# Will this change to a Trainium2 kernel pass its check?

The kernel runs 3 model parts in a row (loftr, citri, dsdec) on the 8 cores of one Trainium2 chip. It is written with Tile and Bass and kept as a source tree under src/, which a build step joins into one file. The check builds it, runs it in the instruction-level simulator with the race detector on, and compares the outputs with a reference. The source before the change passes.

## The change

~~~diff
--- a/src/citri/down.py
+++ b/src/citri/down.py
@@ -49,21 +49,22 @@
             nc.vector.tensor_scalar(a.psend[:, o, :], out, bias, None, OP.add).then_inc(k.dve, 1)
     late = sum(o >= 5 for o in blocks)
     return n._replace(pe=n.pe + len(blocks), act=n.act + len(blocks) - late, dve=n.dve + late)
+OWN = (6, 5)
 def own(k, n, blocks):
     for o in blocks:
-        out = k.a.f32(6 + o // 4)[:, o % 4 * 128:o % 4 * 128 + 128]
+        out = k.a.f32(OWN[o // 4])[:, o % 4 * 128:o % 4 * 128 + 128]
         product(k, out, ((block(k.a.wdown, i, o), k.a.hid2[:, i, 0, 0:128]) for i in range(8)), start=o % 4 == 0, stop=False, shared=True)
     return n
-def parts(k, n):
+def parts(k, n, h):
+    a = k.a
     k.nc.tensor.wait_ge(k.pair.parts, HALF)
-    for h in range(2):
-        k.nc.tensor.matmul(k.a.f32(6 + h), k.a.ident[:], k.a.precv[:, 4 * h:4 * h + 4, :], start=False, stop=True, skip_group_check=True).then_inc(k.pe, 1)
-    return n._replace(pe=n.pe + 2)
-def gated(k, n, h, pe):
+    k.nc.tensor.matmul(a.f32(OWN[h]), a.ident[:], a.precv[:, 4 * h:4 * h + 4, :], start=False, stop=True, skip_group_check=True).then_inc(k.pe, 1)
+    return n._replace(pe=n.pe + 1)
+def gated(k, n, blocks, pe):
     a = k.a
     k.nc.vector.wait_ge(k.pe, pe)
-    for o in range(4 * h, 4 * h + 4):
-        src = a.f32(6 + h)[:, o % 4 * 128:o % 4 * 128 + 128]
+    for o in blocks:
+        src = a.f32(OWN[o // 4])[:, o % 4 * 128:o % 4 * 128 + 128]
         k.nc.vector.scalar_tensor_tensor(a.y1T[:, o, :], src, a.gl[:, 2, o:o + 1], a.y0o[:, o % 4, :], OP.mult, OP.add).then_inc(k.dve, 1)
-    return n._replace(dve=n.dve + 4)
+    return n._replace(dve=n.dve + len(blocks))
 
--- a/src/citri/out.py
+++ b/src/citri/out.py
@@ -1,7 +1,7 @@
 def turn(k, n, dve, mark):
     nc, a = k.nc, k.a
+    nc.tensor.wait_ge(k.dve, dve)
     for b in range(8):
-        nc.tensor.wait_ge(k.dve, dve - 7 + max(b, 4))
         ins = nc.tensor.transpose(a.bf(6)[:, b * 128:b * 128 + 128], a.y1T[:, b, :], a.ident[:])
     ins.then_inc(k.pe, 1)
     nc.scalar.wait_ge(k.pe, n.pe + 1)
--- a/src/citri/plan.py
+++ b/src/citri/plan.py
@@ -3,6 +3,6 @@
     "ones10 vc2 diag wdown vr3 vc3 csb cs turn ub mu2 c2 c2q rs3 pat qs qpad whose "
 )
 PAIR = (
-    "brow pat y0o gb2 h3 h3p hid2 vc2 wup wdown wsq wuk ysb lat4 lat5 rot latT3 vc3 wq3 wkv wex "
+    "brow pat y0o gb2 h3 h3p hid2 vc2 wup wdown wsq wuk ysb latT3 vc3 wq3 wkv wex "
 )
 
--- a/src/common/kernel.py
+++ b/src/common/kernel.py
@@ -7,7 +7,7 @@
 RING = 8
 SMALL = "gains taps citri dsdec edge x0 x1 loftr keys values latent bdown"
 SECTIONS = "state dense pair gate attend project mlp final"
-MARKS = "taps begun norm3 state gate kvs qs mixs os hid3 pair y0 y0r y1r h3 parts rows1 y1 out0 out1 out2 out3"
+MARKS = "taps begun begun1 norm3 state gate kvs qs mixs os hid3 pair y0 y0r y1r h3 parts rows1 y1 out0 out1 out2 out3"
 ROWS = "y0 y1 fs"
 class Kernel:
     def __init__(self, tc, ins, outs):
--- a/src/dsdec/cache.py
+++ b/src/dsdec/cache.py
@@ -28,17 +28,16 @@
             copy(k.a.latT[first + i][:, 2 * h:2 * h + 2, :].rearrange("p c s -> p (c s)"), k.a.bf(pair[h])).then_inc(sem, 1)
     m = len(banks)
     return n._replace(act=n.act + (0 if alone else m), dve=n.dve + (len(halves) * m if alone else m))
-def latents(k, n, first, banks):
-    banks = [(x, y, (k.act, n.act + left), (k.dve, n.dve + left)) for x, y, left in banks]
+def latents(k, n, first, *banks):
     return copied(k, turned(k, n, first, banks), first, banks, n.pe)
-def rotary(k, n, banks):
+def rotary(k, n, i, bank, *free):
     nc, a = k.nc, k.a
     stream.wait(nc.tensor, k, ROT)
-    for i in range(3):
-        bank = a.bf(banks[i])
-        transposes.turn(k, banks[i], ((a.rot[:, 2 * i + b, j, :], b * 512 + j * 128) for b in range(2) for j in range(4))).then_inc(k.pe, 1)
-        engine, copy, sem = ((nc.scalar, nc.scalar.copy, k.act) if i == 1 else (nc.vector, nc.vector.tensor_copy, k.dve))
-        engine.wait_ge(k.pe, n.pe + i + 1)
-        copy(a.rotT[:, 2 * i:2 * i + 2, :].rearrange("p b s -> p (b s)"), bank[0:64, :]).then_inc(sem, 1)
-    return n._replace(pe=n.pe + 3, act=n.act + 1, dve=n.dve + 2)
+    for sem, value in free:
+        nc.tensor.wait_ge(sem, value)
+    transposes.turn(k, bank, ((a.rot[:, 2 * i + b, j, :], b * 512 + j * 128) for b in range(2) for j in range(4))).then_inc(k.pe, 1)
+    engine, copy, sem = ((nc.scalar, nc.scalar.copy, k.act) if i == 1 else (nc.vector, nc.vector.tensor_copy, k.dve))
+    engine.wait_ge(k.pe, n.pe + 1)
+    copy(a.rotT[:, 2 * i:2 * i + 2, :].rearrange("p b s -> p (b s)"), a.bf(bank)[0:64, :]).then_inc(sem, 1)
+    return n._replace(pe=n.pe + 1, act=n.act + (i == 1), dve=n.dve + (i != 1))
 
--- a/src/dsdec/latent.py
+++ b/src/dsdec/latent.py
@@ -15,11 +15,11 @@
     nc.vector.tensor_tensor(a.newg[:], lat, spread(a.vc3[:, VEC["g_c"]:VEC["g_c"] + 4], 2, 6), OP.mult).then_inc(k.dve, 1)
     nc.vector.tensor_copy(a.krt[:], a.bf(0)[0:64, 24:30]).then_inc(k.dve, 1)
     return n._replace(act=n.act + 1, dve=n.dve + 2)
-def sums(k, n):
+def sums(k, n, g):
     nc, a = k.nc, k.a
-    nc.tensor.wait_ge(k.act, n.act)
+    nc.tensor.wait_ge(k.act, g.act)
     product(k, a.f32(1)[:, 0:6], ((a.ones5[:], a.lsq[:, c * 6:c * 6 + 6]) for c in range(4))).then_inc(k.pe, 1)
-    nc.tensor.wait_ge(k.dve, n.dve)
+    nc.tensor.wait_ge(k.dve, g.dve)
     nc.tensor.matmul(a.f32(2)[0:64, 0:6], a.turn[:], a.krt[:], start=True, stop=True).then_inc(k.pe, 1)
     nc.scalar.wait_ge(k.pe, n.pe + 1)
     nc.scalar.activation(out=a.lrs[:], in_=a.f32(1)[:, 0:6], func=AF.Ln, bias=a.eps[:, 1:2]).then_inc(k.act, 1)
--- a/src/dsdec/load.py
+++ b/src/dsdec/load.py
@@ -13,12 +13,11 @@
     return stream.pieces((k.a.wq3[:], k.ins["dsdec_w_q"].rearrange("(b p) c -> p b c", p=128), ()))
 def latent(k):
     k.nc.sync.dma_start(out=k.a.wkv[:], in_=k.ins["dsdec_w_kv"].rearrange("(b p) c -> p b c", p=128)).then_inc(k.small.latent, 16)
-def second(k):
-    return [*(cache(k, b) for b in range(4, 6)), rotary(k)]
 def third(k):
-    return [*(values(k, b) for b in range(4)), (k.a.wo3[:], k.ins["dsdec_w_o"].rearrange("(b p) c -> p b c", p=128), ())]
+    return [*(cache(k, b) for b in range(4, 6)), rotary(k), *(values(k, b) for b in range(4))]
 def fourth(k):
-    return [*stream.pieces(columns_of(k, k.a.wgate, "gate")), *stream.pieces(columns_of(k, k.a.wupg, "up")), *down(k)]
+    o = k.a.wo3[:], k.ins["dsdec_w_o"].rearrange("(b p) c -> p b c", p=128), ()
+    return [o, *stream.pieces(columns_of(k, k.a.wgate, "gate")), *stream.pieces(columns_of(k, k.a.wupg, "up")), *down(k)]
 def down(k):
     w = k.ins["dsdec_w_down"].rearrange("(r i) c -> i r c", r=8)
     t = k.a.wdown3[:].rearrange("p (r o) c -> p r o c", o=3)
--- a/src/dsdec/plan.py
+++ b/src/dsdec/plan.py
@@ -1,10 +1,10 @@
 LAT, WUK, WQ, ROT, WUV, WO, WGATE, WUP, WDOWN = (2, 7, 14, 15, 24, 25), 22, 17, 26, 27, 31, 32, 36, 40
 GATE = (
-    "ident eps e2r sq sqb vc2 gl wex wuk x3f x3 x3q r3 r3c ones10 wq3 wkv qn qr turn wukT rot rotT lat4 lat5 latT4 latT5 wuv0 wuv1 wuv2 wuv3 wo3 wdown hid2 precv y0o y1T "
+    "ident eps e2r sq sqb vc2 gl wex wuk x3f x3 x3q r3 r3c ones10 wq3 wkv qn qr turn wukT rot rotT lat4 lat5 latT4 latT5 wuv0 wuv1 wuv2 wuv3 wdown hid2 "
 )
 ATTEND = (
-    "ones5 ident eps qall qpad kvall latn lsq newg lrs vc3 krt turn latT0 latT1 latT2 latT3 latT4 latT5 rotT newT P smx sown snew dg PT whose pn PTn lat0 lat1 lat2 lat3 lat4 lat5 ctxT wuv0 wuv1 wuv2 "
-    "wuv3 wgate wupg wdown3 fall "
+    "wdown hid2 precv gl y0o y1T ones5 ident eps qall qpad kvall latn lsq newg lrs vc3 krt turn latT0 latT1 latT2 latT3 latT4 latT5 rotT newT P smx sown snew dg PT whose pn PTn lat0 lat1 lat2 lat3 lat4 lat5 ctxT wuv0 wuv1 wuv2 "
+    "wuv3 wo3 wgate wupg wdown3 fall "
 )
 PROJECT = (
     "ones5 wo3 mixall "
--- a/src/dsdec/scores.py
+++ b/src/dsdec/scores.py
@@ -1,6 +1,6 @@
 from src.common.gemm import product
 from src.common.ops import AX, OP
-BANKS, NEW = (4, 6), 5
+BANKS, NEW = (4, 7), 3
 def pack(k, n):
     for h, (copy, sem) in enumerate(((k.nc.vector.tensor_copy, k.dve), (k.nc.scalar.copy, k.act))):
         src = k.a.qall[:].rearrange("p r (c h) b -> p h c b r", h=2)[:, h]
--- a/src/schedule.py
+++ b/src/schedule.py
@@ -126,7 +126,6 @@
         stream.behind(k, 1)
         stream.run(k, plan2.WSQ, [load2.squeeze(k), load3.keys(k), load2.excite(k)])
         load3.latent(k)
-        stream.run(k, plan3.LAT[4], load3.second(k))
         n = up.run(k, n, False, free=[before - 3 + b for b in range(4)], between=down.rows(k, n, before))
         n = cache.copied(k, n._replace(pe=n.pe + 1), 3, two, pe)
         n = gate.sums(k, n, k.mark.gate)
@@ -139,57 +138,59 @@
     return n
 def third(k, n):
     a = k.a
-    with section(k, "gate", "01234567", plan3.GATE, ("kvs", 1, "kvs"), ("qs", 2, "qs y1r")):
+    with section(k, "gate", "0123456", plan3.GATE, ("kvs", 1, "kvs"), ("qs", 2, "qs")):
         stream.behind(k, 2)
-        stream.run(k, plan3.WUV, load3.third(k))
+        stream.run(k, plan3.LAT[4], load3.third(k))
         t = cache.turn_keys(k, n, 5)
         n = gate.excite(k, t, lambda n: cache.copy_keys(k, n, 5, t.pe))
         n = down.own(k, n, range(4))
         n = gate.forward(k, n)
         n = q = query3.project(k, n)
         n = query3.absorb(k, n, q, k.mark.qs, k.mark.kvs)
-        n = w = down.parts(k, down.own(k, n, range(4, 8)))
-        n = down.gated(k, n, 0, w.pe - 1)
-        k.nc.tensor.wait_ge(k.mark.qs, 2)
-        k.nc.tensor.wait_ge(k.mark.kvs, 1)
-        n = cache.rotary(k, n, (1, 2, 3))
-        n = g = down.gated(k, n, 1, w.pe)
-        n = cache.latents(k, n, 4, ((4, 0, 0), (5, 1, 0)))
-        n = out2.turn(k, n, g.dve, k.mark.y1r)
+        n = r = cache.rotary(k, n, 0, 2)
+        n = cache.rotary(k, n, 1, 0, (k.act, q.act))
+        n = cache.latents(k, n, 4, (5, 1, (k.mark.qs, 2), (k.mark.qs, 2)))
+        n = cache.latents(k, n, 5, (3, 2, (k.mark.kvs, 1), (k.dve, r.dve)))
+        n = cache.rotary(k, n, 2, 4)
         close(k, n, "gate")
     return n
 def fourth(k, n):
-    with section(k, "attend", "01234567", plan3.ATTEND, ("mixs", 1, "mixs")):
+    with section(k, "attend", "01234567", plan3.ATTEND, ("mixs", 1, "mixs"), ("begun1", 1, "y1r")):
+        k.nc.gpsimd.nop().then_inc(k.mark.begun1, 1)
         stream.behind(k, 3)
-        stream.run(k, plan3.WGATE, load3.fourth(k))
+        stream.run(k, plan3.WO, load3.fourth(k))
         t = latent.turn(k, n)
         n = p = scores.pack(k, t)
         n = final.blank(k, n)
         n = vectors.pad(k, vectors.pad(k, n, k.a.wgate), k.a.wupg)
+        n = y = down.parts(k, down.own(k, n, range(4, 6)), 0)
+        n = down.gated(k, n, range(2), y.pe)
         n = g = latent.gains(k, n, t.pe)
+        n = down.gated(k, n, range(2, 4), y.pe)
         k.nc.tensor.wait_ge(k.act, p.act)
         k.nc.tensor.wait_ge(k.dve, p.dve)
         n = scores.past(k, n, 0, range(2))
-        n = key = latent.sums(k, n)
+        n = key = latent.sums(k, n, g)
         n = u = scores.past(k, n, 0, range(2, 5))
         n = weights.maximum(k, n, 0, u.pe)
         n = scores.new(k, n, key.dve)
         n = b = weights.bias(k, n, 0)
         n = e = weights.powers(k, n, 0, b.dve)
         n = v = scores.past(k, n, 1, range(5))
+        n = y = down.parts(k, down.own(k, n, range(6, 8)), 1)
         n = f = weights.factors(k, n, 0, e.act)
         n = c = weights.turn(k, n, 0, f.dve)
         n = weights.maximum(k, n, 1, v.pe)
         n = b = weights.bias(k, n, 1)
         n = x = latent.back(k, n, key.dve)
-        consts.warm(k, 7, 8)
+        n = y = down.gated(k, n, range(4, 8), y.pe)
         n = e = weights.powers(k, n, 1, b.dve)
+        n = out2.turn(k, n, y.dve, k.mark.y1r)
         n = context.context(k, n, 0, (0, 1), ((k.act, c.act), (k.dve, x.dve)))
         n = f = weights.factors(k, n, 1, e.act)
         n = c = weights.turn(k, n, 1, f.dve)
         n = context.context(k, n, 0, (2, 3), ())
         n = context.context(k, n, 1, range(4), ((k.dve, c.dve),))
-        consts.warm(k, 7, 4)
         n = context.copies(k, n, n.pe)
         n = context.mix(k, n, k.mark.mixs)
         consts.warm(k, 3, 24)
@@ -210,20 +211,20 @@
     n = third(k, n)
     query3.scatter(k)
     stream.release(k)
+    n = fourth(k, n)
     with solo(k, "rows1", k.y1[:, :], a.y1r[:]):
         rows.send(k, (out2.places(k, k.y1), k.far.y1, k.sent.y1, ((k.mark.y1r, 1),)))
         k.nc.gpsimd.nop().then_inc(k.mark.rows1, 1)
     k.tc.no_sync_barrier()
-    n = fourth(k, n)
-    with solo(k, "y0", k.y0[:, :], a.y0r[:]):
-        rows.landed(k, k.y0, k.far.y0, pieces[0], out.places(k, k.y0), k.own.y0, (k.mark.y0r, 1), k.mark.y0)
-    rows.store(k, k.y0[:, :], k.outs[0][:, :])
     oproj3.gather_mix(k)
     with section(k, "project", "34", plan3.PROJECT, ("os", 1, "os")):
         n = oproj3.oproj(k, n, k.mark.os)
         consts.warm(k, 3, 32)
         close(k, n, "project")
-    oproj3.gather_o(k)
+    with solo(k, "y0", k.y0[:, :], a.y0r[:]):
+        rows.landed(k, k.y0, k.far.y0, pieces[0], out.places(k, k.y0), k.own.y0, (k.mark.y0r, 1), k.mark.y0)
+    sent = oproj3.gather_o(k)
+    rows.store(k, k.y0[:, :], k.outs[0][:, :], sent)
     with section(k, "mlp", "2356", plan3.MLP, ("hid3", 1, "hid3")):
         consts.warm(k, 6, 16)
         n = mlp3.norm(k, n)
~~~

## Review

The change moves down.parts, down.gated, out2.turn and the load of wo3 from the gate section into the attend section, and adds the mark begun1. What does src/schedule.py order in the fourth section and the main body before the change, in lines 159 to 238?

~~~text
$ cat -n src/schedule.py | sed -n '159,238p'
159	        close(k, n, "gate")
160	    return n
161	def fourth(k, n):
162	    with section(k, "attend", "01234567", plan3.ATTEND, ("mixs", 1, "mixs")):
163	        stream.behind(k, 3)
164	        stream.run(k, plan3.WGATE, load3.fourth(k))
165	        t = latent.turn(k, n)
166	        n = p = scores.pack(k, t)
167	        n = final.blank(k, n)
168	        n = vectors.pad(k, vectors.pad(k, n, k.a.wgate), k.a.wupg)
169	        n = g = latent.gains(k, n, t.pe)
170	        k.nc.tensor.wait_ge(k.act, p.act)
171	        k.nc.tensor.wait_ge(k.dve, p.dve)
172	        n = scores.past(k, n, 0, range(2))
173	        n = key = latent.sums(k, n)
174	        n = u = scores.past(k, n, 0, range(2, 5))
175	        n = weights.maximum(k, n, 0, u.pe)
176	        n = scores.new(k, n, key.dve)
177	        n = b = weights.bias(k, n, 0)
178	        n = e = weights.powers(k, n, 0, b.dve)
179	        n = v = scores.past(k, n, 1, range(5))
180	        n = f = weights.factors(k, n, 0, e.act)
181	        n = c = weights.turn(k, n, 0, f.dve)
182	        n = weights.maximum(k, n, 1, v.pe)
183	        n = b = weights.bias(k, n, 1)
184	        n = x = latent.back(k, n, key.dve)
185	        consts.warm(k, 7, 8)
186	        n = e = weights.powers(k, n, 1, b.dve)
187	        n = context.context(k, n, 0, (0, 1), ((k.act, c.act), (k.dve, x.dve)))
188	        n = f = weights.factors(k, n, 1, e.act)
189	        n = c = weights.turn(k, n, 1, f.dve)
190	        n = context.context(k, n, 0, (2, 3), ())
191	        n = context.context(k, n, 1, range(4), ((k.dve, c.dve),))
192	        consts.warm(k, 7, 4)
193	        n = context.copies(k, n, n.pe)
194	        n = context.mix(k, n, k.mark.mixs)
195	        consts.warm(k, 3, 24)
196	        close(k, n, "attend")
197	    return n
198	def run(k):
199	    a = k.a
200	    pieces = [len(rows.sends(places[0])) for places in (out.places(k, k.y0), out2.places(k, k.y1))]
201	    n = first(k)
202	    state.gather(k)
203	    n, *two = second(k, n)
204	    pair.norm(k, lambda arm: rows.arm_sends(k, arm, out.places(k, k.y0), k.far.y0, k.sent.y0, ((k.mark.y0r, 1),)), k.y0[:, :], a.y0r[:])
205	    stream.release(k)
206	    n = half(k, n, *two)
207	    gate.gather(k)
208	    stream.release(k)
209	    pair.parts(k, n)
210	    n = third(k, n)
211	    query3.scatter(k)
212	    stream.release(k)
213	    with solo(k, "rows1", k.y1[:, :], a.y1r[:]):
214	        rows.send(k, (out2.places(k, k.y1), k.far.y1, k.sent.y1, ((k.mark.y1r, 1),)))
215	        k.nc.gpsimd.nop().then_inc(k.mark.rows1, 1)
216	    k.tc.no_sync_barrier()
217	    n = fourth(k, n)
218	    with solo(k, "y0", k.y0[:, :], a.y0r[:]):
219	        rows.landed(k, k.y0, k.far.y0, pieces[0], out.places(k, k.y0), k.own.y0, (k.mark.y0r, 1), k.mark.y0)
220	    rows.store(k, k.y0[:, :], k.outs[0][:, :])
221	    oproj3.gather_mix(k)
222	    with section(k, "project", "34", plan3.PROJECT, ("os", 1, "os")):
223	        n = oproj3.oproj(k, n, k.mark.os)
224	        consts.warm(k, 3, 32)
225	        close(k, n, "project")
226	    oproj3.gather_o(k)
227	    with section(k, "mlp", "2356", plan3.MLP, ("hid3", 1, "hid3")):
228	        consts.warm(k, 6, 16)
229	        n = mlp3.norm(k, n)
230	        n = mlp3.gate(k, n, k.mark.hid3)
231	        consts.warm(k, 6, 24)
232	        close(k, n, "mlp")
233	    with solo(k, "y1", k.y1[:, :], a.y1r[:]):
234	        rows.landed(k, k.y1, k.far.y1, pieces[1], out2.places(k, k.y1), k.own.y1, (k.mark.y1r, 1), k.mark.y1)
235	    sent = mlp3.gather_hidden(k)
236	    rows.store(k, k.y1[:, :], k.outs[1][:, :], sent)
237	    with section(k, "final", "01234", plan3.FINAL, *((f"out{q}", 1, f"y2r{q}") for q in range(4))):
238	        n = d = down3.down(k, n)
~~~

The shown lines of src/schedule.py do not place memory. Which files of src/ exist, so that the placement of tiles, banks and the stream of loads can be opened next?

~~~text
$ wc -l src/*
    1 src/NAME
  206 src/build.py
    8 src/citri/config.py
   41 src/citri/conv.py
   68 src/citri/down.py
   62 src/citri/gate.py
   24 src/citri/load.py
   27 src/citri/norm.py
   11 src/citri/out.py
   13 src/citri/pair.py
    7 src/citri/plan.py
   29 src/citri/up.py
  104 src/common/arena.py
   48 src/common/consts.py
   17 src/common/cores.py
   21 src/common/exchange.py
    9 src/common/gemm.py
   26 src/common/kernel.py
   39 src/common/norms.py
   10 src/common/ops.py
   38 src/common/rows.py
   10 src/common/sections.py
   25 src/common/softmax.py
   25 src/common/stream.py
    5 src/common/transposes.py
   43 src/dsdec/cache.py
    3 src/dsdec/config.py
   37 src/dsdec/context.py
   14 src/dsdec/down.py
   25 src/dsdec/final.py
   38 src/dsdec/latent.py
   25 src/dsdec/load.py
   45 src/dsdec/mlp.py
   16 src/dsdec/oproj.py
   17 src/dsdec/plan.py
   57 src/dsdec/query.py
   37 src/dsdec/scores.py
   49 src/dsdec/vectors.py
   24 src/dsdec/weights.py
    6 src/loftr/config.py
   71 src/loftr/kv.py
   34 src/loftr/load.py
   62 src/loftr/mlp.py
   44 src/loftr/norm.py
   26 src/loftr/oproj.py
   19 src/loftr/out.py
    7 src/loftr/plan.py
   45 src/loftr/query.py
   21 src/loftr/state.py
    9 src/main.py
  245 src/schedule.py
 1893 total
~~~

The load lists change in third and fourth of src/dsdec/load.py. How does src/common/stream.py number the loads, put them on queues and make engines wait for them?

~~~text
$ cat -n src/common/stream.py | sed -n '1,80p'
1	from src.common.kernel import RING
2	def run(k, first, loads):
3	    sp = k.nc.sync
4	    for i, (out, src, credits) in enumerate(loads, first):
5	        if i >= RING:
6	            sp.wait_ge(k.ring[i % RING], 16 * (i // RING))
7	        for sem, value in credits:
8	            sp.wait_ge(sem, value)
9	        sp.dma_start(out=out, in_=src).then_inc(k.ring[i % RING], 16)
10	PIECES = 4
11	def pieces(load):
12	    out, src, credits = load
13	    m = out.shape[1] // PIECES
14	    return [(out[:, i * m:i * m + m], src[:, i * m:i * m + m], () if i else credits) for i in range(PIECES)]
15	def landed(k, i):
16	    return k.ring[i % RING], 16 * (i // RING + 1)
17	def wait(engine, k, i, count=1):
18	    for j in range(count):
19	        engine.wait_ge(*landed(k, i + j))
20	def release(k):
21	    k.tc.no_sync_barrier()
22	    k.nc.gpsimd.nop().then_inc(k.go, 1)
23	    k.tc.no_sync_barrier()
24	def behind(k, i):
25	    k.nc.sync.wait_ge(k.go, i)
~~~

src/common/stream.py lines 2 to 9 wait on one ring slot per load from number 8 on, and third now starts at LAT[4]. Where does src/common/arena.py place the tiles, and which ones share bytes?

~~~text
$ cat -n src/common/arena.py | sed -n '1,80p'
1	from src.common.ops import BF, F32
2	BASE, END = 16640, 229344
3	BANKS = 8
4	def lay(base, *items):
5	    out = {}
6	    for name, shape, dtype in items:
7	        size = 4 if dtype == F32 else 2
8	        for n in shape[1:]:
9	            size *= n
10	        out[name] = (base, shape, dtype)
11	        base += -(-size // 32) * 32
12	    return out, base
13	CONST = [
14	    ("ident", [128, 128], BF), ("ones5", [128, 128], BF), ("ones10", [128, 128], BF), ("ones11", [128, 128], BF),
15	    ("e0", [128, 184], BF), ("edge", [128, 4], F32), ("eps", [128, 4], F32), ("brow", [128, 4, 512], BF),
16	    ("vr1", [8, 128], BF), ("vr1b", [20, 128], BF), ("vc1", [128, 28], F32), ("vr2", [88, 128], BF), ("vr2b", [57, 128], BF), ("vc2", [128, 145], F32),
17	    ("vr3", [36, 128], BF), ("vc3", [128, 36], F32), ("turn", [64, 64], BF),
18	    ("whose", [96, 2, 6], BF), ("cs", [64, 2], F32), ("csb", [64, 2], BF),
19	]
20	ACT1 = [
21	    ("x", [128, 2, 512], BF), ("xh", [128, 2, 512], BF), ("st1", [128, 2, 6], F32), ("mv1", [128, 2, 2], F32), ("rs1", [128, 2], F32),
22	    ("hT", [128, 4, 192], BF), ("neg", [128, 2, 512], F32), ("ek", [128, 2, 512], BF), ("kk", [128, 2, 512], BF), ("vv", [128, 2, 4, 129], BF),
23	    ("ssend", [128, 4, 65], BF), ("sall", [128, 8, 260], BF), ("sn", [128, 4, 128], BF), ("sd", [128, 4, 128], BF),
24	    ("qT", [128, 4, 184], BF), ("mixT", [128, 4, 184], BF), ("x1b", [128, 4, 184], BF), ("c1", [128, 4, 184], BF), ("c1q", [128, 4, 184], BF),
25	    ("mu1", [128, 184], F32), ("rs2", [128, 184], F32), ("h2", [128, 4, 185], BF), ("gb1", [128, 8], F32), ("hid1", [128, 8, 184], BF),
26	]
27	KEEP = [("y0c", [128, 4, 184], BF), ("y0o", [128, 4, 128], BF), ("y0r", [128, 2, 512], BF)]
28	ACT2 = [
29	    ("ub", [128, 8, 128], BF), ("c2", [128, 8, 128], BF), ("c2q", [128, 8, 128], BF), ("mu2", [128, 128], F32), ("rs3", [128, 128], F32),
30	    ("h3", [128, 8, 129], BF), ("gb2", [128, 8], F32), ("h3p", [128, 8, 129], BF),
31	    ("hid2", [128, 8, 2, 132], BF), ("pat", [128, 14], BF), ("precv", [128, 8, 128], BF), ("ysb", [128, 8], BF),
32	    ("e2s", [128, 121], BF), ("e2r", [128, 8, 121], BF), ("sq", [128, 4], F32), ("sqb", [128, 1], BF), ("gl", [128, 3, 8], F32),
33	    ("y1T", [128, 8, 128], BF), ("y1r", [128, 1024], BF),
34	]
35	ACT3 = [
36	    ("x3f", [128, 8, 48], F32), ("x3", [128, 8, 48], BF), ("x3q", [128, 8, 48], BF), ("r3", [128, 48], F32), ("r3c", [48, 1], F32),
37	    ("qn", [128, 2, 48], BF), ("qr", [64, 2, 48], BF), ("qs", [128, 8, 10, 6], BF), ("qall", [128, 8, 10, 6], BF), ("qpad", [128, 5, 6, 32], BF),
38	    ("kvs", [48, 72], BF), ("kvall", [6, 8, 72], BF), ("latn", [6, 512], BF), ("lsq", [128, 24], BF), ("newg", [128, 4, 6], F32), ("lrs", [128, 6], F32), ("krt", [64, 6], BF),
39	    ("newT", [128, 5, 6], BF), ("P", [96, 2, 512], BF), ("smx", [96, 2, 6], F32), ("sown", [96, 2, 3], F32), ("snew", [96, 2], F32), ("dg", [96, 2, 96], BF), ("PT", [128, 2, 4, 96], BF), ("pn", [96, 2, 6], BF), ("PTn", [6, 2, 96], BF), ("ctxT", [128, 4, 96], BF),
40	    ("y2T", [128, 16, 48], BF), *((f"y2r{q}", [48, 512], BF) for q in range(4)), ("rotT", [64, 6, 512], BF),
41	]
42	PSEND = [("psend", [128, 8, 128], BF)]
43	ACT3B = [
44	    ("mixs", [128, 16, 6], BF), ("mixall", [128, 8, 96], BF), ("os", [128, 2, 48], BF), ("oall", [128, 8, 96], BF),
45	    ("xn", [128, 16, 48], F32), ("xnq", [128, 16, 48], BF), ("xg2", [128, 16, 48], BF), ("r4", [128, 48], F32),
46	    ("gt", [128, 3, 48], F32), ("tt", [128, 3, 48], F32), ("ut", [128, 3, 48], F32), ("hid3", [128, 3, 48], BF), ("fs", [128, 96], BF),
47	]
48	W1 = [("wk", [128, 4, 512], BF), ("wv", [128, 4, 512], BF), ("wq", [128, 4, 512], BF), ("wo", [128, 4, 512], BF)]
49	W1B = [("wdown", [128, 8, 1024], BF)]
50	W1C = [("wupg", [128, 16, 384], BF)]
51	W2 = [("wmup", [128, 4, 1024], BF), ("wmdown", [128, 8, 512], BF)]
52	W2B = [(f"wuv{b}", [128, 2048], BF) for b in range(4)]
53	W3 = [("wup", [128, 8, 1024], BF)]
54	W3B = [("wgate", [128, 16, 384], BF), ("hidall", [128, 8, 144], BF), ("fall", [128, 8, 96], BF)]
55	W4 = [(f"latT{b}", [128, 4, 512], BF) for b in range(3)]
56	DIAG = [("diag", [128, 8, 11, 128], BF)]
57	DIAGB = [*((f"latT{b}", [128, 4, 512], BF) for b in range(3, 6)), ("wo3", [128, 16, 256], BF)]
58	LATE = [("wdown3", [128, 24, 256], BF)]
59	OWN = [("wq3", [128, 16, 384], BF), ("wsq", [128, 8, 128], BF), ("wex", [128, 1024], BF), *((f"lat{b}", [128, 4, 512], BF) for b in range(6)),
60	       ("rot", [128, 6, 4, 64], BF),
61	       ("wkv", [128, 16, 72], BF), ("wuk", [128, 4, 2, 128], BF), ("wukT", [128, 2, 512], BF)]
62	def plan():
63	    spots, marks = {}, {}
64	    def put(mark, base, items, room=None):
65	        got, end = lay(base, *items)
66	        assert room is None or end <= base + room, (mark, end - base, room)
67	        spots.update(got)
68	        marks[mark] = end
69	        return end
70	    a = put("const", BASE, CONST)
71	    b = max(put("act1", a, ACT1), put("act3", a, ACT3))
72	    c = put("keep", b, KEEP)
73	    d = put("act2", c, ACT2)
74	    put("psend", spots["c2"][0], PSEND, 2048)
75	    put("act3b", c, ACT3B, 12832)
76	    e = put("w1", d, W1)
77	    put("w1b", d, W1B, e - d)
78	    put("w1c", d, W1C, e - d)
79	    f = put("w2", e, W2)
80	    put("w2b", e, W2B, f - e)
~~~

The bank constants of src/dsdec/scores.py change from 4, 6 and 5 to 4, 7 and 3. Which banks do pack, past and new write?

~~~text
$ cat -n src/dsdec/scores.py | sed -n '1,37p'
1	from src.common.gemm import product
2	from src.common.ops import AX, OP
3	BANKS, NEW = (4, 6), 5
4	def pack(k, n):
5	    for h, (copy, sem) in enumerate(((k.nc.vector.tensor_copy, k.dve), (k.nc.scalar.copy, k.act))):
6	        src = k.a.qall[:].rearrange("p r (c h) b -> p h c b r", h=2)[:, h]
7	        copy(k.a.qpad[:].rearrange("p c b (r h) -> p h c b r", h=2)[:, h, :, :, 0:8], src).then_inc(sem, 1)
8	    return n._replace(act=n.act + 1, dve=n.dve + 1)
9	def span(k, t):
10	    return k.a.f32(BANKS[t])[0:96, :]
11	def new_span(k, t):
12	    return k.a.snew[:, t:t + 1]
13	def past(k, n, t, parts):
14	    nc, a = k.nc, k.a
15	    for c in parts:
16	        for i in range(3):
17	            b, p = 3 * t + i, 128 if c < 4 else 64
18	            keys = a.latT[b][:, c, :] if c < 4 else a.rotT[:, b, :]
19	            ins = nc.tensor.matmul(span(k, t)[32 * i:32 * i + 32], a.qpad[0:p, c, b, :], keys, start=c == 0, stop=c == 4)
20	    if parts[-1] == 4:
21	        ins.then_inc(k.pe, 1)
22	        n = n._replace(pe=n.pe + 1)
23	    return n
24	def new(k, n, keys):
25	    nc, a = k.nc, k.a
26	    nc.tensor.wait_ge(k.dve, keys)
27	    for t in range(2):
28	        s = slice(3 * t, 3 * t + 3)
29	        pieces = [(a.qpad[0:p, c, s, :].rearrange("p b r -> p (b r)"), a.newT[0:p, c, s]) for c, p in enumerate((128, 128, 128, 128, 64))]
30	        ins = product(k, a.f32(NEW)[0:96, s], pieces)
31	    ins.then_inc(k.pe, 1)
32	    nc.vector.wait_ge(k.pe, n.pe + 1)
33	    own = a.whose[:, 0, 0:3].unsqueeze(1).broadcast_to([96, 2, 3])
34	    nc.vector.tensor_tensor(a.sown[:], a.f32(NEW)[0:96, 0:6].rearrange("p (t i) -> p t i", t=2), own, OP.mult).then_inc(k.dve, 1)
35	    nc.vector.wait_ge(k.dve, n.dve + 1)
36	    nc.vector.tensor_reduce(a.snew[:], a.sown[:], AX.X, OP.add).then_inc(k.dve, 1)
37	    return n._replace(pe=n.pe + 1, dve=n.dve + 2)
~~~

The function sums in src/dsdec/latent.py now takes the counts of gains. Which counts do turn, gains, sums and back wait for, and on which banks?

~~~text
$ cat -n src/dsdec/latent.py | sed -n '1,38p'
1	from src.common.gemm import product
2	from src.common.ops import AF, OP, spread
3	from src.common import transposes
4	from src.dsdec.config import VEC
5	def turn(k, n):
6	    kv = k.a.kvall[:].rearrange("b r c -> b (r c)")
7	    transposes.turn(k, 0, ((kv[:, c * 128:min(c * 128 + 128, 576)], c * 6) for c in range(5))).then_inc(k.pe, 1)
8	    return n._replace(pe=n.pe + 1)
9	def gains(k, n, pe):
10	    nc, a = k.nc, k.a
11	    nc.scalar.wait_ge(k.pe, pe)
12	    nc.scalar.activation(out=a.lsq[:], in_=a.bf(0)[:, 0:24], func=AF.Square).then_inc(k.act, 1)
13	    nc.vector.wait_ge(k.act, n.act + 1)
14	    lat = a.bf(0)[:, 0:24].rearrange("p (c b) -> p c b", c=4)
15	    nc.vector.tensor_tensor(a.newg[:], lat, spread(a.vc3[:, VEC["g_c"]:VEC["g_c"] + 4], 2, 6), OP.mult).then_inc(k.dve, 1)
16	    nc.vector.tensor_copy(a.krt[:], a.bf(0)[0:64, 24:30]).then_inc(k.dve, 1)
17	    return n._replace(act=n.act + 1, dve=n.dve + 2)
18	def sums(k, n):
19	    nc, a = k.nc, k.a
20	    nc.tensor.wait_ge(k.act, n.act)
21	    product(k, a.f32(1)[:, 0:6], ((a.ones5[:], a.lsq[:, c * 6:c * 6 + 6]) for c in range(4))).then_inc(k.pe, 1)
22	    nc.tensor.wait_ge(k.dve, n.dve)
23	    nc.tensor.matmul(a.f32(2)[0:64, 0:6], a.turn[:], a.krt[:], start=True, stop=True).then_inc(k.pe, 1)
24	    nc.scalar.wait_ge(k.pe, n.pe + 1)
25	    nc.scalar.activation(out=a.lrs[:], in_=a.f32(1)[:, 0:6], func=AF.Ln, bias=a.eps[:, 1:2]).then_inc(k.act, 1)
26	    nc.scalar.wait_ge(k.act, n.act + 1)
27	    nc.scalar.activation(out=a.lrs[:], in_=a.lrs[:], func=AF.Exp, scale=-0.5).then_inc(k.act, 1)
28	    nc.vector.wait_ge(k.pe, n.pe + 2)
29	    nc.vector.tensor_copy(a.newT[0:64, 4, :], a.f32(2)[0:64, 0:6]).then_inc(k.dve, 1)
30	    nc.vector.wait_ge(k.act, n.act + 2)
31	    nc.vector.tensor_tensor(a.newT[:, 0:4, :], a.newg[:], spread(a.lrs[:], 1, 4), OP.mult).then_inc(k.dve, 1)
32	    return n._replace(pe=n.pe + 2, act=n.act + 2, dve=n.dve + 2)
33	def back(k, n, dve):
34	    k.nc.tensor.wait_ge(k.dve, dve)
35	    transposes.turn(k, 3, ((k.a.newT[:, c, :], c * 128) for c in range(4))).then_inc(k.pe, 1)
36	    k.nc.vector.wait_ge(k.pe, n.pe + 1)
37	    k.nc.vector.tensor_copy(k.a.latn[:], k.a.bf(3)[0:6, 0:512]).then_inc(k.dve, 1)
38	    return n._replace(pe=n.pe + 1, dve=n.dve + 1)
~~~

The functions own, parts and gated of src/citri/down.py change their banks from 6 and 7 to 6 and 5. Where are partial, begin and the earlier uses of these banks?

~~~text
$ cat -n src/citri/down.py | sed -n '1,68p'
1	from src.citri.config import NEXT, SUM, VEC
2	from src.citri.pair import HALF
3	from src.citri.plan import WDOWN
4	from src.common import stream
5	from src.common.gemm import block, product
6	from src.common.ops import AF, OP
7	W, BANK = 14, 5
8	def begin(k, n):
9	    a = k.a
10	    k.nc.gpsimd.memset(a.pat[:, 0:6], 1.0).then_inc(k.pool, 1)
11	    k.nc.gpsimd.memset(a.pat[:, 6:7], 128.0).then_inc(k.pool, 1)
12	    k.nc.gpsimd.memset(a.pat[:, 7:14], 0.0).then_inc(k.pool, 1)
13	    return n._replace(pool=n.pool + 3)
14	def bias(k):
15	    k.nc.sync.dma_start(out=k.a.brow[0:1, 0:2, :].rearrange("o i c -> o (i c)"), in_=k.ins["citri_b_down0"].rearrange("(o c) -> o c", o=1)).then_inc(k.small.bdown, 16)
16	def rows(k, n, act):
17	    nc, a = k.nc, k.a
18	    out = [a.f32(BANK)[:, o * W:o * W + W] for o in range(8)]
19	    def piece(i):
20	        nc.tensor.wait_ge(k.act, act + i + 1)
21	        for o in range(8):
22	            ins = nc.tensor.matmul(out[o], block(a.wdown, i, o), a.hid2[:, i, :, NEXT.start:SUM + 1:2], start=False, stop=i == 7, skip_group_check=True)
23	        return ins
24	    def between(o):
25	        if o == 0:
26	            stream.wait(nc.tensor, k, WDOWN)
27	            nc.tensor.wait_ge(k.small.bdown, 16)
28	            for i in range(8):
29	                nc.tensor.matmul(out[i], a.brow[:, i // 4, i % 4 * 128:i % 4 * 128 + 128], a.pat[:], start=i == 0, stop=False, skip_group_check=True)
30	        elif o > 1:
31	            piece(o - 2)
32	        if o == 7:
33	            piece(6)
34	            piece(7).then_inc(k.pe, 1)
35	    return between
36	def partial(k, n, blocks, act):
37	    nc, a = k.nc, k.a
38	    for i, o in enumerate(blocks):
39	        out = a.f32(o % 4)[:, 0:128]
40	        if o >= 4:
41	            nc.tensor.wait_ge(k.act, act + o - 3)
42	        product(k, out, ((block(a.wdown, i, o), a.hid2[:, i, 1, 0:128]) for i in range(8))).then_inc(k.pe, 1)
43	        at = VEC["b_down"] + o
44	        bias = a.vc2[:, at:at + 1]
45	        (nc.scalar if o < 5 else nc.vector).wait_ge(k.pe, n.pe + i + 1)
46	        if o < 5:
47	            nc.scalar.activation(out=a.psend[:, o, :], in_=out, func=AF.Identity, bias=bias).then_inc(k.act, 1)
48	        else:
49	            nc.vector.tensor_scalar(a.psend[:, o, :], out, bias, None, OP.add).then_inc(k.dve, 1)
50	    late = sum(o >= 5 for o in blocks)
51	    return n._replace(pe=n.pe + len(blocks), act=n.act + len(blocks) - late, dve=n.dve + late)
52	def own(k, n, blocks):
53	    for o in blocks:
54	        out = k.a.f32(6 + o // 4)[:, o % 4 * 128:o % 4 * 128 + 128]
55	        product(k, out, ((block(k.a.wdown, i, o), k.a.hid2[:, i, 0, 0:128]) for i in range(8)), start=o % 4 == 0, stop=False, shared=True)
56	    return n
57	def parts(k, n):
58	    k.nc.tensor.wait_ge(k.pair.parts, HALF)
59	    for h in range(2):
60	        k.nc.tensor.matmul(k.a.f32(6 + h), k.a.ident[:], k.a.precv[:, 4 * h:4 * h + 4, :], start=False, stop=True, skip_group_check=True).then_inc(k.pe, 1)
61	    return n._replace(pe=n.pe + 2)
62	def gated(k, n, h, pe):
63	    a = k.a
64	    k.nc.vector.wait_ge(k.pe, pe)
65	    for o in range(4 * h, 4 * h + 4):
66	        src = a.f32(6 + h)[:, o % 4 * 128:o % 4 * 128 + 128]
67	        k.nc.vector.scalar_tensor_tensor(a.y1T[:, o, :], src, a.gl[:, 2, o:o + 1], a.y0o[:, o % 4, :], OP.mult, OP.add).then_inc(k.dve, 1)
68	    return n._replace(dve=n.dve + 4)
~~~

The attend section uses weights between the new down.own and down.gated. Which banks and counts does turn of src/dsdec/weights.py use?

~~~text
$ cat -n src/dsdec/weights.py | sed -n '1,24p'
1	from src.common import softmax
2	from src.dsdec.config import SCALE
3	from src.dsdec.scores import span
4	def maximum(k, n, t, pe):
5	    return softmax.maximum(k, n, span(k, t), k.a.smx[:, t, :], pe)
6	def bias(k, n, t):
7	    return softmax.bias(k, n, k.a.snew[:, t:t + 1], k.a.smx[:, t, :], SCALE)
8	def powers(k, n, t, dve):
9	    return softmax.powers(k, n, span(k, t), k.a.P[:, t, :], k.a.snew[:, t:t + 1], k.a.smx[:, t, :], SCALE, dve)
10	def factors(k, n, t, act):
11	    a = k.a
12	    return softmax.factors(k, n, a.smx[:, t, :], act, (a.dg[:, t, :], a.ident[0:96, 0:96]), (a.pn[:, t, :], a.whose[:, t, :]))
13	def turn(k, n, t, dve):
14	    nc, a = k.nc, k.a
15	    bank = a.f32(2 + t)
16	    nc.tensor.wait_ge(k.dve, dve)
17	    for j in range(4):
18	        nc.tensor.matmul(bank[:, j * 96:j * 96 + 96], a.P[:, t, j * 128:j * 128 + 128], a.dg[:, t, :], start=True, stop=True)
19	    nc.tensor.matmul(bank[0:6, 384:480], a.pn[:, t, :], a.ident[0:96, 0:96], start=True, stop=True).then_inc(k.pe, 1)
20	    engine, copy, sem = ((nc.scalar, nc.scalar.copy, k.act), (nc.vector, nc.vector.tensor_copy, k.dve))[t]
21	    engine.wait_ge(k.pe, n.pe + 1)
22	    copy(a.PT[:, t].rearrange("p j c -> p (j c)"), bank[:, 0:384]).then_inc(sem, 1)
23	    copy(a.PTn[:, t, :], bank[0:6, 384:480]).then_inc(sem, 1)
24	    return n._replace(pe=n.pe + 1, **({"dve": n.dve + 2} if t else {"act": n.act + 2}))
~~~

src/common/arena.py lines 77 and 78 put wdown and wupg at one base d, and the change makes attend read wdown while loading wupg. Lines 49 and 50 show wdown of 8 x 1024 and wupg of 16 x 384. Do the loads of wupg in src/dsdec/load.py carry credits that wait for the last read of wdown?

~~~text
$ cat -n src/dsdec/load.py | sed -n '1,25p'
1	from src.common import stream
2	def cache(k, b):
3	    return k.a.lat[b][:], k.ins["dsdec_lat_past"][b].rearrange("(p j) c -> p j c", p=128), ()
4	def columns_of(k, tile, name):
5	    return tile[:, :, 0:352], k.ins["dsdec_w_" + name].rearrange("(b p) c -> p b c", p=128), ()
6	def values(k, b):
7	    return k.a.wuv[b][:], k.ins["dsdec_w_uv"].rearrange("(b p) h e -> p b (h e)", p=128)[:, b], ()
8	def keys(k):
9	    return k.a.wuk[:], k.ins["dsdec_w_uk"].rearrange("(b p) h e -> p b h e", p=128), ()
10	def rotary(k):
11	    return k.a.rot[:], k.ins["dsdec_rot_past"].rearrange("b (p j) c -> p b j c", p=128), ()
12	def queries(k):
13	    return stream.pieces((k.a.wq3[:], k.ins["dsdec_w_q"].rearrange("(b p) c -> p b c", p=128), ()))
14	def latent(k):
15	    k.nc.sync.dma_start(out=k.a.wkv[:], in_=k.ins["dsdec_w_kv"].rearrange("(b p) c -> p b c", p=128)).then_inc(k.small.latent, 16)
16	def second(k):
17	    return [*(cache(k, b) for b in range(4, 6)), rotary(k)]
18	def third(k):
19	    return [*(values(k, b) for b in range(4)), (k.a.wo3[:], k.ins["dsdec_w_o"].rearrange("(b p) c -> p b c", p=128), ())]
20	def fourth(k):
21	    return [*stream.pieces(columns_of(k, k.a.wgate, "gate")), *stream.pieces(columns_of(k, k.a.wupg, "up")), *down(k)]
22	def down(k):
23	    w = k.ins["dsdec_w_down"].rearrange("(r i) c -> i r c", r=8)
24	    t = k.a.wdown3[:].rearrange("p (r o) c -> p r o c", o=3)
25	    return [*((t[:, :, o, :], w[128 * o:128 * o + 128], ()) for o in range(2)), (t[0:96, :, 2, :], w[256:352], ())]
~~~

src/schedule.py line 168 pads k.a.wgate and k.a.wupg in attend before down.own reads wdown. Which engine writes which bytes in vectors.pad, and what do the lines of src/dsdec/vectors.py wait for?

~~~text
$ cat -n src/dsdec/vectors.py | sed -n '1,49p'
1	from src.common import consts
2	from src.common.ops import OP
3	def vectors(k):
4	    a, ins, sp = k.a, k.ins, k.nc.sync
5	    consts.rows(sp, k.small.dsdec, a.vr3, [ins["dsdec_" + v] for v in ("g_a", "g_m", "g_c")])
6	    for i, name in enumerate(("dsdec_cos", "dsdec_sin")):
7	        for h in range(2):
8	            sp.dma_start(out=a.csb[32 * h:32 * h + 32, i:i + 1], in_=ins[name].rearrange("o c -> c o")).then_inc(k.small.dsdec, 16)
9	def columns(k, n, bank):
10	    k.nc.tensor.wait_ge(k.small.dsdec, 112)
11	    return consts.turn(k, n, k.a.vr3, 36, bank, k.a.vc3[:])
12	def turn(k, n):
13	    nc, a = k.nc, k.a
14	    nc.gpsimd.memset(a.turn[:], 0.0).then_inc(k.pool, 1)
15	    for i, (base, fill) in enumerate(((-32, 1.0), (32, -1.0))):
16	        nc.gpsimd.wait_ge(k.pool, n.pool + i + 1)
17	        nc.gpsimd.affine_select(out=a.turn[:], in_=a.turn[:], compare_op=OP.not_equal, fill=fill, base=base, pattern=[[1, 64]],
18	                                channel_multiplier=-1).then_inc(k.pool, 1)
19	    nc.vector.wait_ge(k.small.dsdec, 112)
20	    nc.vector.tensor_copy(a.cs[:], a.csb[:]).then_inc(k.dve, 1)
21	    nc.vector.wait_ge(k.dve, n.dve + 1)
22	    nc.vector.wait_ge(k.pool, n.pool + 3)
23	    nc.vector.tensor_scalar(a.turn[:], a.turn[:], a.cs[:, 1:2], None, OP.mult).then_inc(k.dve, 1)
24	    nc.vector.wait_ge(k.dve, n.dve + 2)
25	    nc.vector.scalar_tensor_tensor(a.turn[:], a.ident[0:64, 0:64], a.cs[:, 0:1], a.turn[:], OP.mult, OP.add).then_inc(k.dve, 1)
26	    return n._replace(dve=n.dve + 3, pool=n.pool + 3)
27	def blank(k, n):
28	    a = k.a
29	    for t in (a.qs[:], a.qpad[:]):
30	        k.nc.gpsimd.memset(t, 0.0).then_inc(k.pool, 1)
31	    k.nc.vector.memset(a.whose[:], 0.0).then_inc(k.dve, 1)
32	    k.nc.vector.wait_ge(k.dve, n.dve + 1)
33	    for t in range(2):
34	        for i in range(3):
35	            k.nc.vector.memset(a.whose[32 * i:32 * i + 32, t, 3 * t + i:3 * t + i + 1], 1.0).then_inc(k.dve, 1)
36	    return n._replace(dve=n.dve + 7, pool=n.pool + 2)
37	def pad(k, n, w):
38	    k.nc.gpsimd.memset(w[:, :, 352:384], 0.0).then_inc(k.pool, 1)
39	    return n._replace(pool=n.pool + 1)
40	def gains(k, n, w, first, width, *ready):
41	    v, g = k.nc.vector, k.a.vc3[:, first:first + 16]
42	    for sem, value in ready:
43	        v.wait_ge(sem, value)
44	    for i in range(8, 16):
45	        v.tensor_scalar(w[:, i, 0:width], w[:, i, 0:width], g[:, i:i + 1], None, OP.mult).then_inc(k.dve, 1)
46	    for i in range(8):
47	        v.wait_ge(k.dve, n.dve + i + 1)
48	        v.scalar_tensor_tensor(w[:, i, 0:width], w[:, i, 0:width], g[:, i:i + 1], w[:, i + 8, 0:width], OP.mult, OP.add).then_inc(k.dve, 1)
49	    return n._replace(dve=n.dve + 16)
~~~

src/dsdec/vectors.py line 38 lets Pool zero columns 352 to 383 of wupg, and src/dsdec/load.py line 21 loads wupg without credits; neither waits for the wdown reads of down.own. The reads of wdown go through block and product, so the columns covered matter. Which slice of wdown does block return in src/common/gemm.py, so that its bytes can be laid against wupg?

~~~text
$ cat -n src/common/gemm.py | sed -n '1,9p'
1	def product(k, out, pieces, start=True, stop=True, shared=False):
2	    pieces = list(pieces)
3	    for i, (w, x, *waits) in enumerate(pieces):
4	        for sem, value in waits:
5	            k.nc.tensor.wait_ge(sem, value)
6	        ins = k.nc.tensor.matmul(out, w, x, start=start and i == 0, stop=stop and i == len(pieces) - 1, skip_group_check=shared)
7	    return ins
8	def block(w, i, o, size=128):
9	    return w[:, i, o * size:o * size + size]
~~~

src/common/gemm.py lines 8 and 9 give columns o*128 to o*128+127 in each of the 8 rows of wdown. The order of Pool at the start of attend depends on final.blank, called at src/schedule.py line 167 ahead of the two pads. Does src/dsdec/final.py make Pool wait for any PE count there?

~~~text
$ cat -n src/dsdec/final.py | sed -n '1,25p'
1	from src.common.ops import OP
2	from src.common import rows, transposes
3	from src.common.cores import arrivals
4	def blank(k, n):
5	    k.nc.gpsimd.memset(k.a.fall[:], 0.0).then_inc(k.pool, 1)
6	    return n._replace(pool=n.pool + 1)
7	def send(k, n, ends):
8	    places = [[(k.a.fall[:, r, :], k.a.fs[:])] for r in range(8)]
9	    rows.send(k, (places, k.far.fs, k.sent.fs, ((k.dve, n.dve),), 0), ends=(*ends, (k.sent.fs, 1, 0)))
10	def total(k, n):
11	    nc, a = k.nc, k.a
12	    o = a.fall[:].rearrange("p r (i t) -> p (r i) t", i=2)
13	    nc.vector.wait_ge(k.dve, n.dve)
14	    nc.vector.tensor_tensor(a.y2T[:, 0:2, :], a.fs[:].rearrange("p (i t) -> p i t", i=2), a.xn[:, 0:2, :], OP.add).then_inc(k.dve, 1)
15	    nc.vector.wait_ge(k.far.fs, arrivals(1))
16	    for q in range(4):
17	        at, end = max(4 * q, 2), 4 * q + 4
18	        nc.vector.tensor_tensor(a.y2T[:, at:end, :], o[:, at:end, :], a.xn[:, at:end, :], OP.add).then_inc(k.dve, 1)
19	    for q in range(4):
20	        nc.tensor.wait_ge(k.dve, n.dve + q + 2)
21	        transposes.turn(k, q, ((a.y2T[:, 4 * q + b, :], b * 128) for b in range(4))).then_inc(k.pe, 1)
22	        engine, copy = ((nc.scalar, nc.scalar.copy), (nc.vector, nc.vector.tensor_copy))[q % 2]
23	        engine.wait_ge(k.pe, n.pe + q + 1)
24	        copy(a.y2r[q][:], a.bf(q)[0:48, 0:512]).then_inc(getattr(k.mark, f"out{q}"), 1)
25	    return n._replace(pe=n.pe + 4, dve=n.dve + 5)
~~~

src/dsdec/final.py line 5 showed a Pool memset without a PE wait. Does the changed kernel stop on the unordered wdown and wupg accesses?

## Verdict

1. The change moves down.own for blocks 4 to 7, parts, gated and out2.turn from gate to attend, and lists wdown beside wupg in ATTEND.
2. src/common/arena.py lines 77 and 78 place wdown and wupg at one base d. Before, the own reads lay in gate, and the wupg writes in attend.
3. In attend, Pool zeroes wupg[:, :, 352:384] (src/dsdec/vectors.py line 38) after final.blank, with no PE wait; the sync queue loads wupg with empty credits (src/dsdec/load.py line 5), waiting for go and ring counts.
4. PE reads wdown through src/common/gemm.py line 9. Row 1 of the memset covers bytes 768+704=1472 to 1536; block i=0, o=5 covers 1280 to 1536. They overlap, and nothing read orders them. The loads of wupg also overlap blocks 4 to 7. This likely fires.
5. Banks: NEW=3 is read by DVE before weights.turn waits f.dve, so back may write bank 3; bank 6 is overwritten after out2.turn waits y.dve. These close. Load numbers 24 to 30 and 31 onward match the plan.
6. Open: y0 landing, gather and rows1 order, and waits on precv were not followed to the end. Also open is whether a bad read of wdown is reported ahead of the race; a data race is likely first.

Forecast: data race.

## The check

~~~text
tile_stack_loftr_citri_dsdec.py: 49 modules, 1737 lines
E   concourse.bass_interp.WorkerRaceCondition: Worker process crashed during simulation: 1 (exit code 1), 2 (exit code 1), 3 (exit code 1), 4 (exit code 1), 5 (exit code 1), 6 (exit code 1), 7 (exit code 1), 8 (exit code 1)
E   Worker 1 raised bass_rust.RaceCondition: Single-core race (core 0)
E   READ(timed_kernel/wdown_211) without proper synchronization with prior op WRITE(timed_kernel/wupg_212) that updates ring4 to 80, but this READ only waited on ring4 >= 48. The prior op is SDMA packets on HWDGE queue of SP (qSPDynamicHW) engines 0,1,2,3,4,5,6,7,8,9,10,11,12,13,14,15 (#63 on engine 0).
E   Prior Instruction I-4625 :  SP DMACopy wait:S[fin_gate]>=4 out=[dt.bfloat16@timed_kernel/wupg_212_set:[[6144, 128], [384, 4], [1, 352]]] in=[dt.bfloat16@dsdec_w_up_set:[[352, 128], [45056, 4], [1, 352]]] queue=qSPDynamicHW mode=Copy oob_is_err=True cce_op=AluOpType.bypass single_packet=False ant_dge_precooked=True  update:S[ring4]+=16 layer=timed_kernel
E   Current Instruction I-4648 :  PE Matmult out=[dt.float32@bank5_set:[[512, 128], [1, 128]]] in=[dt.bfloat16@timed_kernel/hid2_182_set:[[2112, 128], [1, 128]], dt.bfloat16@timed_kernel/wdown_211_set+512:[[8192, 128], [1, 128]]] start_tensor_calc=True stop_tensor_calc=False tile_size=(128, 128) tile_position=(0, 0)  layer=timed_kernel
E   Prior WRITE AP: PhysicalAccessPattern(ap=[[6144, 128], [384, 4], [1, 352]], offset=0, dtype=dt.bfloat16, dynamic_ap_info=None, memref='timed_kernel/wupg_212', memsetref='timed_kernel/wupg_212_set', shape_register=None, bass_ap=None)
E   Current READ AP: PhysicalAccessPattern(ap=[[8192, 128], [1, 128]], offset=512, dtype=dt.bfloat16, dynamic_ap_info=None, memref='timed_kernel/wdown_211', memsetref='timed_kernel/wdown_211_set', shape_register=None, bass_ap=None)
E   Shadow view of prior WRITE:1553
E   Shadow view of current READ:1149
E   Prior Instruction Traceback:
E     File "test_sim_stack_loftr_citri_dsdec.py", line 1161, in test_tile_stack_loftr_citri_dsdec
E       _rtest()
E     File "test_sim_stack_loftr_citri_dsdec.py", line 867, in test_tile_stack_loftr_citri_dsdec
E       _ret = tile_stack_loftr_citri_dsdec_kernel(tc, ins, outs)
E     File "src/main.py:9, in tile_stack_loftr_citri_dsdec_kernel
E       schedule__run(common_kernel__Kernel(tc, ins, outs))
E     File "src/schedule.py:214, in schedule__run
E       n = schedule__fourth(k, n)
E     File "src/schedule.py:161, in schedule__fourth
E       common_stream__run(k, dsdec_plan__WO, dsdec_load__fourth(k))
E     File "src/common/stream.py:9, in common_stream__run
E       sp.dma_start(out=out, in_=src).then_inc(k.ring[i % common_kernel__RING], 16)
E   Current Instruction Traceback:
E     File "test_sim_stack_loftr_citri_dsdec.py", line 1161, in test_tile_stack_loftr_citri_dsdec
E       _rtest()
E     File "test_sim_stack_loftr_citri_dsdec.py", line 867, in test_tile_stack_loftr_citri_dsdec
E       _ret = tile_stack_loftr_citri_dsdec_kernel(tc, ins, outs)
E     File "src/main.py:9, in tile_stack_loftr_citri_dsdec_kernel
E       schedule__run(common_kernel__Kernel(tc, ins, outs))
E     File "src/schedule.py:214, in schedule__run
E       n = schedule__fourth(k, n)
E     File "src/schedule.py:166, in schedule__fourth
E       n = y = citri_down__parts(k, citri_down__own(k, n, range(4, 6)), 0)
E     File "src/citri/down.py:56, in citri_down__own
E       common_gemm__product(k, out, ((common_gemm__block(k.a.wdown, i, o), k.a.hid2[:, i, 0, 0:128]) for i in range(8)), start=o % 4 == 0, stop=False, shared=True)
E     File "src/common/gemm.py:6, in common_gemm__product
E       ins = k.nc.tensor.matmul(out, w, x, start=start and i == 0, stop=stop and i == len(pieces) - 1, skip_group_check=shared)
E   caused by RuntimeError: in instruction I-4648: OpDebugInfo(OpDebugInfoData { op_name: None, tensorizer_id: None, filename: Some("tile_stack_loftr_citri_dsdec.py"), lineno: Some(172), bass_funcname: Some("common_gemm__product"), kernel_name: Some("test_tile_stack_loftr_citri_dsdec:timed_kernel"), 
E   (The other workers' errors are in this exception's `raised`, and on stderr.)
1 failed
~~~

## Finding the cause

The printed race is on core 0: the SP load of wupg at ring4 80 was followed by the PE read of wdown in down.own, which had only waited for ring4 48. Where in the changed fourth of src/schedule.py stand the first load, the pads and the last own?

~~~text
$ cat -n src/schedule.py | sed -n '137,200p'
137	        close(k, n, "pair")
138	    return n
139	def third(k, n):
140	    a = k.a
141	    with section(k, "gate", "0123456", plan3.GATE, ("kvs", 1, "kvs"), ("qs", 2, "qs")):
142	        stream.behind(k, 2)
143	        stream.run(k, plan3.LAT[4], load3.third(k))
144	        t = cache.turn_keys(k, n, 5)
145	        n = gate.excite(k, t, lambda n: cache.copy_keys(k, n, 5, t.pe))
146	        n = down.own(k, n, range(4))
147	        n = gate.forward(k, n)
148	        n = q = query3.project(k, n)
149	        n = query3.absorb(k, n, q, k.mark.qs, k.mark.kvs)
150	        n = r = cache.rotary(k, n, 0, 2)
151	        n = cache.rotary(k, n, 1, 0, (k.act, q.act))
152	        n = cache.latents(k, n, 4, (5, 1, (k.mark.qs, 2), (k.mark.qs, 2)))
153	        n = cache.latents(k, n, 5, (3, 2, (k.mark.kvs, 1), (k.dve, r.dve)))
154	        n = cache.rotary(k, n, 2, 4)
155	        close(k, n, "gate")
156	    return n
157	def fourth(k, n):
158	    with section(k, "attend", "01234567", plan3.ATTEND, ("mixs", 1, "mixs"), ("begun1", 1, "y1r")):
159	        k.nc.gpsimd.nop().then_inc(k.mark.begun1, 1)
160	        stream.behind(k, 3)
161	        stream.run(k, plan3.WO, load3.fourth(k))
162	        t = latent.turn(k, n)
163	        n = p = scores.pack(k, t)
164	        n = final.blank(k, n)
165	        n = vectors.pad(k, vectors.pad(k, n, k.a.wgate), k.a.wupg)
166	        n = y = down.parts(k, down.own(k, n, range(4, 6)), 0)
167	        n = down.gated(k, n, range(2), y.pe)
168	        n = g = latent.gains(k, n, t.pe)
169	        n = down.gated(k, n, range(2, 4), y.pe)
170	        k.nc.tensor.wait_ge(k.act, p.act)
171	        k.nc.tensor.wait_ge(k.dve, p.dve)
172	        n = scores.past(k, n, 0, range(2))
173	        n = key = latent.sums(k, n, g)
174	        n = u = scores.past(k, n, 0, range(2, 5))
175	        n = weights.maximum(k, n, 0, u.pe)
176	        n = scores.new(k, n, key.dve)
177	        n = b = weights.bias(k, n, 0)
178	        n = e = weights.powers(k, n, 0, b.dve)
179	        n = v = scores.past(k, n, 1, range(5))
180	        n = y = down.parts(k, down.own(k, n, range(6, 8)), 1)
181	        n = f = weights.factors(k, n, 0, e.act)
182	        n = c = weights.turn(k, n, 0, f.dve)
183	        n = weights.maximum(k, n, 1, v.pe)
184	        n = b = weights.bias(k, n, 1)
185	        n = x = latent.back(k, n, key.dve)
186	        n = y = down.gated(k, n, range(4, 8), y.pe)
187	        n = e = weights.powers(k, n, 1, b.dve)
188	        n = out2.turn(k, n, y.dve, k.mark.y1r)
189	        n = context.context(k, n, 0, (0, 1), ((k.act, c.act), (k.dve, x.dve)))
190	        n = f = weights.factors(k, n, 1, e.act)
191	        n = c = weights.turn(k, n, 1, f.dve)
192	        n = context.context(k, n, 0, (2, 3), ())
193	        n = context.context(k, n, 1, range(4), ((k.dve, c.dve),))
194	        n = context.copies(k, n, n.pe)
195	        n = context.mix(k, n, k.mark.mixs)
196	        consts.warm(k, 3, 24)
197	        close(k, n, "attend")
198	    return n
199	def run(k):
200	    a = k.a
~~~

The message names a first piece of wupg, so the load list could be split or gated. How do the changed lines of src/dsdec/load.py build the list of fourth?

~~~text
$ cat -n src/dsdec/load.py | sed -n '1,25p'
1	from src.common import stream
2	def cache(k, b):
3	    return k.a.lat[b][:], k.ins["dsdec_lat_past"][b].rearrange("(p j) c -> p j c", p=128), ()
4	def columns_of(k, tile, name):
5	    return tile[:, :, 0:352], k.ins["dsdec_w_" + name].rearrange("(b p) c -> p b c", p=128), ()
6	def values(k, b):
7	    return k.a.wuv[b][:], k.ins["dsdec_w_uv"].rearrange("(b p) h e -> p b (h e)", p=128)[:, b], ()
8	def keys(k):
9	    return k.a.wuk[:], k.ins["dsdec_w_uk"].rearrange("(b p) h e -> p b h e", p=128), ()
10	def rotary(k):
11	    return k.a.rot[:], k.ins["dsdec_rot_past"].rearrange("b (p j) c -> p b j c", p=128), ()
12	def queries(k):
13	    return stream.pieces((k.a.wq3[:], k.ins["dsdec_w_q"].rearrange("(b p) c -> p b c", p=128), ()))
14	def latent(k):
15	    k.nc.sync.dma_start(out=k.a.wkv[:], in_=k.ins["dsdec_w_kv"].rearrange("(b p) c -> p b c", p=128)).then_inc(k.small.latent, 16)
16	def third(k):
17	    return [*(cache(k, b) for b in range(4, 6)), rotary(k), *(values(k, b) for b in range(4))]
18	def fourth(k):
19	    o = k.a.wo3[:], k.ins["dsdec_w_o"].rearrange("(b p) c -> p b c", p=128), ()
20	    return [o, *stream.pieces(columns_of(k, k.a.wgate, "gate")), *stream.pieces(columns_of(k, k.a.wupg, "up")), *down(k)]
21	def down(k):
22	    w = k.ins["dsdec_w_down"].rearrange("(r i) c -> i r c", r=8)
23	    t = k.a.wdown3[:].rearrange("p (r o) c -> p r o c", o=3)
24	    return [*((t[:, :, o, :], w[128 * o:128 * o + 128], ()) for o in range(2)), (t[0:96, :, 2, :], w[256:352], ())]
~~~

The loads at WUP and WDOWN would stand later on the sync queue if gated. Which ring slots does src/dsdec/mlp.py wait for, and on which engines?

~~~text
$ cat -n src/dsdec/mlp.py | sed -n '1,45p'
1	from src.common import exchange, stream
2	from src.common.gemm import block, product
3	from src.common.ops import AF, OP, spread
4	from src.dsdec.config import VEC
5	from src.dsdec.plan import WGATE, WUP
6	def norm(k, n):
7	    nc, a = k.nc, k.a
8	    o = a.oall[:].rearrange("p r (i t) -> p (r i) t", i=2)
9	    half = (slice(0, 8), slice(8, 16))
10	    for h in half:
11	        nc.vector.tensor_tensor(a.xn[:, h, :], a.x3[:], o[:, h, :], OP.add).then_inc(k.dve, 1)
12	    for i, h in enumerate(half):
13	        nc.scalar.wait_ge(k.dve, n.dve + i + 1)
14	        nc.scalar.activation(out=a.xnq[:, h, :], in_=a.xn[:, h, :], func=AF.Square).then_inc(k.act, 1)
15	        g = a.vc3[:, VEC["g_m"] + 8 * i:VEC["g_m"] + 8 * i + 8]
16	        nc.vector.wait_ge(k.dve, n.dve + i + 1)
17	        nc.vector.tensor_tensor(a.xg2[:, h, :], a.xn[:, h, :], spread(g, 2, 48), OP.mult).then_inc(k.dve, 1)
18	    product(k, a.f32(5)[:, 0:48], ((a.ones11[:], a.xnq[:, b, :], *[(k.act, n.act + b // 8 + 1)] * (b % 8 == 0)) for b in range(16))).then_inc(k.pe, 1)
19	    nc.scalar.wait_ge(k.pe, n.pe + 1)
20	    nc.scalar.activation(out=a.r4[:], in_=a.f32(5)[:, 0:48], func=AF.Ln, bias=a.eps[:, 1:2]).then_inc(k.act, 1)
21	    nc.scalar.wait_ge(k.act, n.act + 3)
22	    nc.scalar.activation(out=a.r4[:], in_=a.r4[:], func=AF.Exp, scale=-0.5).then_inc(k.act, 1)
23	    nc.scalar.preload_act_table_set("exp_and_others")
24	    return n._replace(pe=n.pe + 1, act=n.act + 4, dve=n.dve + 4)
25	def gate(k, n, mark):
26	    nc, a = k.nc, k.a
27	    for w, load, bank in ((a.wgate, WGATE, 2), (a.wupg, WUP, 3)):
28	        stream.wait(nc.tensor, k, load, stream.PIECES)
29	        for o in range(3):
30	            ready = [[(k.dve, n.dve - 1 + i // 8)] if i % 8 == 0 else [] for i in range(16)]
31	            ins = product(k, a.f32(bank)[:, o * 48:o * 48 + 48], ((block(w, i, o), a.xg2[:, i, :], *ready[i]) for i in range(16)))
32	        ins.then_inc(k.pe, 1)
33	    nc.vector.wait_ge(k.act, n.act)
34	    for i, (out, bank) in enumerate(((a.gt, 2), (a.ut, 3))):
35	        nc.vector.wait_ge(k.pe, n.pe + i + 1)
36	        nc.vector.tensor_tensor(out[:], a.f32(bank)[:, 0:144].rearrange("p (o t) -> p o t", o=3), spread(a.r4[:], 1, 3), OP.mult).then_inc(k.dve, 1)
37	    nc.scalar.wait_ge(k.dve, n.dve + 1)
38	    nc.scalar.activation(out=a.tt[:], in_=a.gt[:], func=AF.Tanh, scale=0.5).then_inc(k.act, 1)
39	    nc.vector.wait_ge(k.act, n.act + 1)
40	    nc.vector.scalar_tensor_tensor(a.tt[:], a.tt[:], 1.0, a.gt[:], OP.add, OP.mult).then_inc(k.dve, 1)
41	    nc.vector.wait_ge(k.dve, n.dve + 3)
42	    nc.vector.scalar_tensor_tensor(a.hid3[:], a.tt[:], 0.5, a.ut[:], OP.mult, OP.mult).then_inc(mark, 1)
43	    return n._replace(pe=n.pe + 2, act=n.act + 1, dve=n.dve + 3)
44	def gather_hidden(k):
45	    return exchange.broadcast(k.tc, (k.a.hidall[:], k.a.hid3[:].rearrange("p o t -> p (o t)"), exchange.GATHER))
~~~

The body of out2.turn, printed in part by the diff, follows the last gated in attend and delivers the y1r mark. Which counts do the changed lines of src/citri/out.py wait for, and which engines copy bank 6?

~~~text
$ cat -n src/citri/out.py | sed -n '1,11p'
1	def turn(k, n, dve, mark):
2	    nc, a = k.nc, k.a
3	    nc.tensor.wait_ge(k.dve, dve)
4	    for b in range(8):
5	        ins = nc.tensor.transpose(a.bf(6)[:, b * 128:b * 128 + 128], a.y1T[:, b, :], a.ident[:])
6	    ins.then_inc(k.pe, 1)
7	    nc.scalar.wait_ge(k.pe, n.pe + 1)
8	    nc.scalar.copy(a.y1r[:], a.bf(6)).then_inc(mark, 1)
9	    return n._replace(pe=n.pe + 1)
10	def places(k, every):
11	    return [[(every[96 + 116 * r:212 + 116 * r, :], k.a.y1r[0:116, :]), (every[12 * r:12 * r + 12, :], k.a.y1r[116:128, :])] for r in range(8)]
~~~

The last own runs on PE behind the wait for pair.parts in down.parts. Which lines of src/citri/pair.py raise that semaphore?

~~~text
$ cat -n src/citri/pair.py | sed -n '1,13p'
1	from src.common import exchange
2	from src.common.sections import solo
3	HALF = 16
4	def norm(k, more, *tensors):
5	    with solo(k, "pair", k.a.h3[:], k.a.h3p[:], *tensors):
6	        exchange.to_partner(k, ((k.mark.h3, 1),), k.a.h3p[:], k.a.h3[:], k.pair.h3, k.pair.credit, more)
7	        k.nc.gpsimd.nop().then_inc(k.mark.pair, 1)
8	    k.tc.no_sync_barrier()
9	def parts(k, n):
10	    with solo(k, "parts", k.a.psend[:], k.a.precv[:]):
11	        exchange.to_partner(k, ((k.pair.credit, HALF), (k.act, n.act), (k.dve, n.dve)), k.a.precv[:], k.a.psend[:], k.pair.parts)
12	        k.nc.gpsimd.nop().then_inc(k.mark.parts, 1)
13	    k.tc.no_sync_barrier()
~~~

The sum of down.own for blocks 0 to 3 is left half finished in bank 6 during gate. Which banks do excite and forward of src/citri/gate.py write, so that bank 6 stays whole until attend?

~~~text
$ cat -n src/citri/gate.py | sed -n '1,62p'
1	from src.citri.config import NEXT, VEC
2	from src.citri.down import BANK, W
3	from src.citri.plan import WEX, WSQ
4	from src.common import exchange, stream
5	from src.common.ops import AF, AX, OP, spread
6	from src.common.gemm import product
7	ROWS, X, SQ = slice(0, 96), slice(96, 120), 120
8	def sums(k, n, mark):
9	    nc, a = k.nc, k.a
10	    y = a.f32(BANK)[:, 0:8 * W].rearrange("p (b j c) -> p b j c", b=8, j=2)
11	    nc.gpsimd.wait_ge(k.pool, n.pool)
12	    nc.gpsimd.tensor_copy(a.e2s[:, X].rearrange("p (b c) -> p b c", b=4), a.y0o[:, :, NEXT]).then_inc(mark, 1)
13	    nc.vector.wait_ge(k.pe, n.pe)
14	    with nc.allow_low_precision(reason="sums of all positions as operands of PE"):
15	        nc.vector.tensor_reduce(a.ysb[:], y[:, :, :, 6], AX.X, OP.add).then_inc(k.dve, 1)
16	    nc.vector.tensor_copy(a.e2s[:, ROWS].rearrange("p (b j c) -> p b j c", b=8, j=2), y[:, :, :, 0:6]).then_inc(mark, 1)
17	    return n._replace(dve=n.dve + 1)
18	def squeeze(k, n, mark):
19	    nc, a = k.nc, k.a
20	    stream.wait(nc.tensor, k, WSQ)
21	    nc.tensor.wait_ge(k.dve, n.dve)
22	    out = a.f32(4)[:, 0:1]
23	    product(k, out, ((a.wsq[:, i, :], a.ysb[:, i:i + 1]) for i in range(8))).then_inc(k.pe, 1)
24	    nc.vector.wait_ge(k.pe, n.pe + 1)
25	    nc.vector.tensor_copy(a.e2s[:, SQ:SQ + 1], out).then_inc(mark, 1)
26	    return n._replace(pe=n.pe + 1)
27	def gather(k):
28	    exchange.broadcast(k.tc, (k.a.e2r[:], k.a.e2s[:], exchange.GATHER))
29	def excite(k, n, more):
30	    nc, a = k.nc, k.a
31	    nc.vector.tensor_reduce(a.sq[:, 0:1], a.e2r[:, :, SQ], AX.X, OP.add).then_inc(k.dve, 1)
32	    nc.scalar.wait_ge(k.dve, n.dve + 1)
33	    nc.scalar.activation(out=a.sqb[:], in_=a.sq[:, 0:1], func=AF.Relu, scale=1 / 1024, bias=a.vc2[:, VEC["b_sq"]:VEC["b_sq"] + 1]).then_inc(k.act, 1)
34	    parts = a.e2r[:, :, ROWS].rearrange("p (q h) (b j c) -> p h j b q c", h=2, b=8, j=2)
35	    for h in range(2):
36	        out = a.x3f[:].rearrange("p b (q h c) -> p h b q c", q=4, h=2)[:, h]
37	        nc.vector.tensor_tensor(out, parts[:, h, 0], parts[:, 1 - h, 1], OP.add).then_inc(k.dve, 1)
38	    n, act = more(n._replace(act=n.act + 1, dve=n.dve + 3)), n.act + 1
39	    stream.wait(nc.tensor, k, WEX)
40	    nc.tensor.wait_ge(k.act, act)
41	    for o in range(8):
42	        ins = nc.tensor.matmul(a.f32(4)[:, o:o + 1], a.wex[:, o * 128:o * 128 + 128], a.sqb[:], start=True, stop=True)
43	    ins.then_inc(k.pe, 1)
44	    nc.vector.wait_ge(k.pe, n.pe + 1)
45	    nc.vector.tensor_tensor(a.gl[:, 1, :], a.f32(4)[:, 0:8], a.vc2[:, VEC["b_ex"]:VEC["b_ex"] + 8], OP.add).then_inc(k.dve, 1)
46	    nc.scalar.wait_ge(k.dve, n.dve + 1)
47	    nc.scalar.activation(out=a.gl[:, 1, :], in_=a.gl[:, 1, :], func=AF.Tanh, scale=0.5).then_inc(k.act, 1)
48	    nc.scalar.preload_act_table_set("natural_log_exp_and_others")
49	    nc.vector.wait_ge(k.act, n.act + 1)
50	    nc.vector.scalar_tensor_tensor(a.gl[:, 2, :], a.gl[:, 1, :], 1.0, a.gl[:, 0, :], OP.add, OP.mult).then_inc(k.dve, 1)
51	    return n._replace(pe=n.pe + 1, act=n.act + 1, dve=n.dve + 2)
52	def forward(k, n):
53	    nc, a = k.nc, k.a
54	    x = a.e2r[:, :, X].rearrange("p r (b c) -> p b r c", b=4)
55	    t = a.x3f[:].rearrange("p b (r c) -> p b r c", r=8)
56	    out = a.x3[:].rearrange("p b (r c) -> p b r c", r=8)
57	    nc.vector.wait_ge(k.dve, n.dve)
58	    nc.vector.tensor_tensor(a.x3f[:], a.x3f[:], spread(a.gl[:, 2, :], 2, 48), OP.mult).then_inc(k.dve, 1)
59	    nc.vector.wait_ge(k.dve, n.dve + 1)
60	    for h in range(2):
61	        nc.vector.tensor_tensor(out[:, 4 * h:4 * h + 4], t[:, 4 * h:4 * h + 4], x, OP.add).then_inc(k.dve, 1)
62	    return n._replace(dve=n.dve + 3)
~~~

src/citri/gate.py writes bank 4 in squeeze and excite and nothing of bank 6; src/citri/pair.py line 11 feeds pair.parts before attend, and src/citri/out.py line 3 waits for the last gated. Does attend run clean once Pool and the sync queue touch wupg after the last read of wdown?

The message names a READ of wdown by PE (src/citri/down.py line 56) against a WRITE of wupg by the sync queue that raises ring4 to 80. src/common/arena.py lines 77 and 78 lay both at base d. The change moved own for blocks 4 to 7 into attend (src/schedule.py lines 166 and 180), where stream.run at line 161 issues the wupg loads with no wait for these reads and line 165 lets Pool zero wupg[:, :, 352:384]. Before, own ended in gate, and the alias rule of Tile put the attend writes behind it; the message shows the DMA still waiting for fin_gate >= 4 alone of the sections. Inside one body Tile adds no order, so PE reads race with both writers. The last parts matmul, counted in y.pe, stands behind the last own on PE.

~~~diff
--- a/src/dsdec/load.py
+++ b/src/dsdec/load.py
@@ -17,7 +17,9 @@
     return [*(cache(k, b) for b in range(4, 6)), rotary(k), *(values(k, b) for b in range(4))]
 def fourth(k):
     o = k.a.wo3[:], k.ins["dsdec_w_o"].rearrange("(b p) c -> p b c", p=128), ()
-    return [o, *stream.pieces(columns_of(k, k.a.wgate, "gate")), *stream.pieces(columns_of(k, k.a.wupg, "up")), *down(k)]
+    return [o, *stream.pieces(columns_of(k, k.a.wgate, "gate"))]
+def fifth(k):
+    return [*stream.pieces(columns_of(k, k.a.wupg, "up")), *down(k)]
 def down(k):
     w = k.ins["dsdec_w_down"].rearrange("(r i) c -> i r c", r=8)
     t = k.a.wdown3[:].rearrange("p (r o) c -> p r o c", o=3)
--- a/src/schedule.py
+++ b/src/schedule.py
@@ -162,7 +162,7 @@
         t = latent.turn(k, n)
         n = p = scores.pack(k, t)
         n = final.blank(k, n)
-        n = vectors.pad(k, vectors.pad(k, n, k.a.wgate), k.a.wupg)
+        n = vectors.pad(k, n, k.a.wgate)
         n = y = down.parts(k, down.own(k, n, range(4, 6)), 0)
         n = down.gated(k, n, range(2), y.pe)
         n = g = latent.gains(k, n, t.pe)
@@ -178,6 +178,10 @@
         n = e = weights.powers(k, n, 0, b.dve)
         n = v = scores.past(k, n, 1, range(5))
         n = y = down.parts(k, down.own(k, n, range(6, 8)), 1)
+        for engine in (k.nc.sync, k.nc.gpsimd):
+            engine.wait_ge(k.pe, y.pe)
+        stream.run(k, plan3.WUP, load3.fifth(k))
+        n = vectors.pad(k, n, k.a.wupg)
         n = f = weights.factors(k, n, 0, e.act)
         n = c = weights.turn(k, n, 0, f.dve)
         n = weights.maximum(k, n, 1, v.pe)
~~~

The race between wdown and wupg should disappear, since the sync queue and Pool wait for y.pe behind the last own on PE. The moved work stays in attend. The kernel likely passes; a second fault in the y0 or rows1 order is possible, since those lines were not followed to the end.

~~~text
tile_stack_loftr_citri_dsdec.py: 49 modules, 1743 lines
Relative error of output 0 in the simulator: 2.839e-03
Relative error of output 1 in the simulator: 3.354e-03
Relative error of output 2 in the simulator: 4.728e-03
1 passed
~~~

The fix was run again with one part left out at a time (lines of the changed kernel):
- src/dsdec/load.py:20: needed; without it: 
- src/schedule.py:165: needed; without it: E   concourse.bass_interp.WorkerRaceCondition: Worker process crashed during simulation: 1 (exit code 1), 2 (exit code 1), 4 (exit code 1), 5 (exit code 1), 6 (exit code 1), 7 (exit code 1), 8 (exit c
- src/schedule.py:181: needed; without it: E   concourse._compat.FailWithoutRetryException: tile_critical(done=...) section critical_4610_attend (traced at src/schedule.py:158): no instruction of the body reads or writes timed_kernel/wupg_212:

## Why

src/common/arena.py places wdown and wupg at one base, d. The change moved down.own for blocks 4 to 7 from gate into attend, whose body also loads wupg on the sync queue and lets Pool zero its columns 352 to 383. The first run ended in RaceCondition: the PE read of wdown had waited for ring4 >= 48, while the wupg load raises ring4 to 80. With both writers held until k.pe reached y.pe, counted behind the last own, the check passed. Restoring the early Pool memset gave WorkerRaceCondition, its line cut before any tile; leaving out the split load list printed no message. In these runs, wupg writes unordered against wdown reads in attend failed; with all own reads in gate, or both writers behind a PE count, the check passed.

Read before the verdict: src/schedule.py:159-238, src/common/stream.py:1-80, src/common/arena.py:1-80, src/dsdec/scores.py:1-37, src/dsdec/latent.py:1-38, src/citri/down.py:1-68, src/dsdec/weights.py:1-24, src/dsdec/load.py:1-25, src/dsdec/vectors.py:1-49, src/common/gemm.py:1-9, src/dsdec/final.py:1-25.
